# Will this change to a Trainium2 kernel pass its check?

The kernel runs 3 model parts in a row (gemma1b, dsv2, olmo1) on the 8 cores of one Trainium2 chip. It is written with Tile and Bass and kept as a source tree under src/, which a build step joins into one file. The check builds it, runs it in the instruction-level simulator with the race detector on, and compares the outputs with a reference. The source before the change passes.

## The change

~~~diff
--- a/src/gemma1b/keys.py
+++ b/src/gemma1b/keys.py
@@ -20,23 +20,23 @@
             nc.tensor.wait_ge(act.sem, counts[i])
             last = nc.tensor.matmul(b[0][:, :OWN], c.ones[:, :], m.ksq[:, i, :], start=i == 0, stop=i == 1)
         total = pe.up(last)
-        turned = entry.turn_queries(env, s, m)
         for part in range(2):
             for k in range(TILES):
                 last = nc.tensor.matmul(b[2][:, OWN * part : OWN * part + OWN], m.wv[:, k, 128 * part : 128 * part + 128], m.xgo[:, k, :], start=k == 0, stop=k == TILES - 1)
         values = pe.up(last)
+        turned = entry.turn_queries(env, s, m)
         shared = heads.share(nc, s, m.krs[:], b[7][:, :OWN], of_x)
+        root = heads.factor(nc, s, m.krs[:], b[0][:, :OWN], c.eps[:, 1:2], shared, total)
         first = norms.root(nc, s, m.rs[:], b[7][:, :OWN], c.eps[:, 4:5], (dve, shared), scale=1.0 / 1152)
         prod = m.kprod[:].rearrange("p (a b) t -> p a b t", a=2)
         terms = heads.products(nc, s, m.kraw, c.cs1, prod, raws)
         heads.sums(nc, s, m.kraw, prod, terms)
-        root = heads.factor(nc, s, m.krs[:], b[0][:, :OWN], c.eps[:, 1:2], shared, total)
-        entry.leave_queries(env, s, m, t, 0, turned)
         nc.vector.wait_ge(act.sem, root)
         dve.up(nc.vector.tensor_tensor(m.kvo[:, 0:2, :], m.kraw[:], norms.over_tiles(m.krs[:], 2), ALU.mult))
         nc.vector.wait_ge(act.sem, first)
         nc.vector.wait_ge(pe.sem, values)
         got = b[2][:, : 2 * OWN].rearrange("p (n t) -> p n t", n=2)
         s.free(dve, dve.up(nc.vector.tensor_tensor(m.kvo[:, 2:4, :], got, norms.over_tiles(m.rs[:], 2), ALU.mult)), m.kvo)
-        entry.leave_queries(env, s, m, t, 1, turned)
+        for g in range(2):
+            entry.leave_queries(env, s, m, t, g, turned)
 
~~~

## Review

The change reorders turn_queries, factor, root and leave_queries in src/gemma1b/keys.py. What does the whole file show about the order of these steps, the banks b[0], b[2], b[7] and the semaphores around them?

~~~text
$ cat -n src/gemma1b/keys.py | sed -n '1,60p'
1	from src.common import norms
2	from src.common.consts import ALU, gain
3	from src.gemma1b import entry, heads
4	from src.gemma1b.config import EARLY, OWN, TILES
5	def run(env, m, t):
6	    nc, lanes, c, b = env.nc, env.lanes, env.c, env.banks
7	    uses = [m.xgo, m.sq, m.wk0, m.wk1, m.wv, m.kprod, m.kraw, m.ksq, m.krs, m.rs, m.kvo, c.ones, c.gain, c.eps, c.cs1, *b[:4], b[7]]
8	    with lanes.section("gemma.keys", uses + entry.query_uses(env, m, t)) as s:
9	        pe, act, dve = s.pe, s.act, s.dve
10	        s.warm()
11	        ready = []
12	        for bank, part in ((b[1], 0), (b[3], 1)):
13	            for k in range(TILES):
14	                w = m.wk0[:, k, :] if k < EARLY else m.wk1[:, k - EARLY, :]
15	                last = nc.tensor.matmul(bank[:, :OWN], w[:, 128 * part : 128 * part + 128], m.xgo[:, k, :], start=k == 0, stop=k == TILES - 1)
16	            ready.append(pe.up(last))
17	        counts, raws = heads.leave(nc, s, m.ksq, m.kraw, b[1][:, :OWN], b[3][:, :OWN], gain(c, "gemma1b_g_kn"), ready)
18	        of_x = pe.up(norms.total(nc, c.ones, b[7][:, :OWN], lambda k: m.sq[:, k, :], TILES))
19	        for i in range(2):
20	            nc.tensor.wait_ge(act.sem, counts[i])
21	            last = nc.tensor.matmul(b[0][:, :OWN], c.ones[:, :], m.ksq[:, i, :], start=i == 0, stop=i == 1)
22	        total = pe.up(last)
23	        turned = entry.turn_queries(env, s, m)
24	        for part in range(2):
25	            for k in range(TILES):
26	                last = nc.tensor.matmul(b[2][:, OWN * part : OWN * part + OWN], m.wv[:, k, 128 * part : 128 * part + 128], m.xgo[:, k, :], start=k == 0, stop=k == TILES - 1)
27	        values = pe.up(last)
28	        shared = heads.share(nc, s, m.krs[:], b[7][:, :OWN], of_x)
29	        first = norms.root(nc, s, m.rs[:], b[7][:, :OWN], c.eps[:, 4:5], (dve, shared), scale=1.0 / 1152)
30	        prod = m.kprod[:].rearrange("p (a b) t -> p a b t", a=2)
31	        terms = heads.products(nc, s, m.kraw, c.cs1, prod, raws)
32	        heads.sums(nc, s, m.kraw, prod, terms)
33	        root = heads.factor(nc, s, m.krs[:], b[0][:, :OWN], c.eps[:, 1:2], shared, total)
34	        entry.leave_queries(env, s, m, t, 0, turned)
35	        nc.vector.wait_ge(act.sem, root)
36	        dve.up(nc.vector.tensor_tensor(m.kvo[:, 0:2, :], m.kraw[:], norms.over_tiles(m.krs[:], 2), ALU.mult))
37	        nc.vector.wait_ge(act.sem, first)
38	        nc.vector.wait_ge(pe.sem, values)
39	        got = b[2][:, : 2 * OWN].rearrange("p (n t) -> p n t", n=2)
40	        s.free(dve, dve.up(nc.vector.tensor_tensor(m.kvo[:, 2:4, :], got, norms.over_tiles(m.rs[:], 2), ALU.mult)), m.kvo)
41	        entry.leave_queries(env, s, m, t, 1, turned)
~~~

keys.py lines 28 to 33 show share, root, products, sums and factor in the old order, but not their engines. Which engine runs each function in heads.py, and on what does factor wait?

~~~text
$ cat -n src/gemma1b/heads.py | sed -n '1,60p'
1	from src.common.consts import ACT, ALU
2	from src.common.norms import root
3	SHARE = 256 * 1e-6 / 1152
4	def leave(nc, s, sq, raw, lo, hi, gains, ready):
5	    squared, raws = [], []
6	    for i, bank in enumerate((lo, hi)):
7	        nc.scalar.wait_ge(s.pe.sem, ready[i])
8	        squared.append(s.act.up(nc.scalar.activation(sq[:, i, :], bank, ACT.Square)))
9	        raws.append(s.act.up(nc.scalar.activation(raw[:, i, :], bank, ACT.Copy, scale=gains[:, i : i + 1])))
10	    return squared, raws
11	def products(nc, s, raw, cs, prod, counts):
12	    dve, out = s.dve, []
13	    for half, other in ((0, 1), (1, 0)):
14	        nc.vector.wait_ge(s.act.sem, counts[half])
15	        dve.up(nc.vector.tensor_tensor(prod[:, half, half, :], raw[:, half, :], cs[:, 0, :], ALU.mult))
16	        out.append(dve.up(nc.vector.tensor_tensor(prod[:, other, half, :], raw[:, half, :], cs[:, 1, :], ALU.mult)))
17	    return out[1] - 1, out[1]
18	def sums(nc, s, out, prod, counts):
19	    nc.vector.wait_ge(s.dve.sem, counts[1])
20	    s.dve.up(nc.vector.tensor_tensor(out[:, 0, :], prod[:, 0, 0, :], prod[:, 0, 1, :], ALU.subtract))
21	    return s.dve.up(nc.vector.tensor_tensor(out[:, 1, :], prod[:, 1, 1, :], prod[:, 1, 0, :], ALU.add))
22	def share(nc, s, out, of_x, ready):
23	    nc.vector.wait_ge(s.pe.sem, ready)
24	    return s.dve.up(nc.vector.tensor_scalar(out, of_x, SHARE, None, ALU.mult))
25	def factor(nc, s, out, of_head, bias, shared, ready):
26	    nc.vector.wait_ge(s.dve.sem, shared)
27	    nc.vector.wait_ge(s.pe.sem, ready)
28	    both = s.dve.up(nc.vector.tensor_tensor(out, out, of_head, ALU.add))
29	    return root(nc, s, out, out, bias, (s.dve, both))
~~~

keys.py calls turn_queries and leave_queries from entry.py. Which engines, banks, tiles and waits do these two functions use?

~~~text
$ cat -n src/gemma1b/entry.py | sed -n '1,70p'
1	from concourse import bass
2	from src.common import norms
3	from src.common.arena import half
4	from src.common.consts import ALU, EPS
5	from src.gemma1b.config import OWN, ROWS, TILES
6	def own_rows(ins, m, pid):
7	    return m.xo, ins["gemma1b_x"].rearrange("(j c) d -> c j d", c=8)[bass.ds(pid, 1), :, :].rearrange("o j d -> (o j) d"), m.xo[:OWN, :]
8	def query_rows(ins, m, pid):
9	    mine = ins["gemma1b_x"].rearrange("(s g p) d -> s p g d", s=2, p=ROWS)[bass.ds(pid % 2, 1), :, :, :]
10	    return m.xq, mine.rearrange("o p g d -> (o p) g d"), m.xq[:ROWS, :, :]
11	def _turned(nc, s, bank, rows, tokens, ident):
12	    spread = rows.rearrange("t (p k) -> t k p", k=TILES)
13	    for k in range(TILES):
14	        last = nc.tensor.transpose(half(bank)[:, tokens * k : tokens * k + tokens], spread[:, k, :], ident)
15	    return s.pe.up(last), half(bank)[:, : tokens * TILES].rearrange("p (n t) -> p n t", n=TILES)
16	def own(env, m, t):
17	    nc, c, b = env.nc, env.c, env.banks
18	    with env.lanes.section("gemma.own", [m.xo, m.xgo, m.sq, t.norm, t.norm32, c.ident, c.ones, c.eps, b[6]]) as s:
19	        dve = s.dve
20	        nc.vector.memset(c.ones[:], 1.0)
21	        for i, value in enumerate(EPS):
22	            nc.vector.memset(c.eps[:, i : i + 1], value)
23	        full, x = _turned(nc, s, b[6], m.xo[:OWN, :], OWN, c.ident[:OWN, :OWN])
24	        got = dve.up(nc.vector.tensor_scalar(t.norm32[:], t.norm[:], 1.0, None, ALU.add))
25	        nc.vector.wait_ge(dve.sem, got)
26	        nc.vector.wait_ge(s.pe.sem, full)
27	        xg = dve.up(nc.vector.tensor_tensor(m.xgo[:], x, norms.over_tokens(t.norm32[:], OWN), ALU.mult))
28	        nc.scalar.wait_ge(dve.sem, xg)
29	        s.act.up(norms.squares(nc, m.sq[:], x))
30	        s.free(dve, xg, m.xgo, t.norm32)
31	def query_uses(env, m, t):
32	    return [m.xq, m.xgq, m.sqq, t.norm32, env.c.ident, env.banks[4], env.banks[5]]
33	def turn_queries(env, s, m):
34	    return [_turned(env.nc, s, env.banks[4 + g], m.xq[:ROWS, g, :], ROWS, env.c.ident[:ROWS, :ROWS]) for g in range(2)]
35	def leave_queries(env, s, m, t, g, turned):
36	    nc, (full, x) = env.nc, turned[g]
37	    at = slice(ROWS * g, ROWS * g + ROWS)
38	    nc.vector.wait_ge(s.pe.sem, full)
39	    xg = s.dve.up(nc.vector.tensor_tensor(m.xgq[:, :, at], x, norms.over_tokens(t.norm32[:], ROWS), ALU.mult))
40	    nc.scalar.wait_ge(s.dve.sem, xg)
41	    s.act.up(norms.squares(nc, m.sqq[:, :, at], x))
42	    if g:
43	        s.free(s.dve, xg, m.xgq)
44	def residual(env, m):
45	    nc, c, b = env.nc, env.c, env.banks
46	    with env.lanes.section("gemma.residual", [m.xo, m.xt, c.ident, b[7]]) as s:
47	        for k in range(TILES):
48	            last = nc.tensor.transpose(half(b[7])[:, 48 * k : 48 * k + 48], m.xo[:OWN, 128 * k : 128 * k + 128], c.ident[:OWN, :OWN])
49	        own = s.pe.up(last)
50	        nc.vector.wait_ge(s.pe.sem, own)
51	        s.dve.up(nc.vector.tensor_copy(m.xt[:].rearrange("p n t -> p (n t)"), half(b[7])[:, 0:432]))
~~~

keys.py line 29 calls norms.root, from src/common/norms.py, with (dve, shared). What does root wait on, and on which engines do its instructions run?

~~~text
$ cat -n src/common/norms.py | sed -n '1,50p'
1	from src.common.consts import ACT
2	def squares(nc, out, src):
3	    return nc.scalar.activation(out, src, ACT.Square)
4	def total(nc, ones, bank, sq, tiles):
5	    for k in range(tiles):
6	        last = nc.tensor.matmul(bank, ones[:, :], sq(k), start=k == 0, stop=k == tiles - 1)
7	    return last
8	def root(nc, s, out, bank, bias, ready, scale=1.0):
9	    line, count = ready
10	    nc.scalar.wait_ge(line.sem, count)
11	    log = s.act.up(nc.scalar.activation(out, bank, ACT.Ln, bias=bias, scale=scale))
12	    nc.scalar.wait_ge(s.act.sem, log)
13	    return s.act.up(nc.scalar.activation(out, out, ACT.Exp, scale=-0.5))
14	def over_tiles(ap, tiles):
15	    return ap.unsqueeze(1).to_broadcast([ap.shape[0], tiles, ap.shape[1]])
16	def over_tokens(ap, tokens):
17	    return ap.unsqueeze(2).to_broadcast([ap.shape[0], ap.shape[1], tokens])
~~~

Line 8 of keys.py opens lanes.section with a list of uses, and s.pe, s.act and s.dve come from it. Where in src are section, up, free and warm defined?

~~~text
$ grep -rnE 'def (section|up|free|warm|wait|leave|begin|over_tiles)\b|^class ' src
src/gemma1b/heads.py:4:def leave(nc, s, sq, raw, lo, hi, gains, ready):
src/common/arena.py:5:class Arena:
src/common/stream.py:1:class Stream:
src/common/order.py:2:class Engine:
src/common/order.py:28:class Engines:
src/common/order.py:35:class Line:
src/common/order.py:42:    def up(self, ins):
src/common/order.py:49:class Section:
src/common/order.py:60:    def free(self, line, count, *tensors):
src/common/order.py:67:    def warm(self):
src/common/order.py:86:class Lanes:
src/common/order.py:91:    def section(self, name, uses):
src/common/env.py:5:class Env:
src/common/exchange.py:4:class Round:
src/common/norms.py:14:def over_tiles(ap, tiles):
src/build.py:43:class Module:
~~~

order.py holds Engine, Line, Section, up, free and warm. heads.sums writes m.kraw on nc.vector (lines 20 and 21) and keys.py line 36 reads it. In the old order factor's add came after sums, so root followed it; now it does not. What do Line and Section add as waits?

~~~text
$ cat -n src/common/order.py | sed -n '1,80p'
1	ENGINES = {"pe": "tensor", "act": "scalar", "dve": "vector", "pool": "gpsimd"}
2	class Engine:
3	    def __init__(self, engines, line, engine):
4	        self.engines, self.line, self.engine, self.waits = engines, line, engine, []
5	    def wait_ge(self, sem, count):
6	        if self.engines.section:
7	            self.waits.append((sem, count))
8	        else:
9	            self.engine.wait_ge(sem, count)
10	    def flush(self):
11	        for sem, count in self.waits:
12	            self.engine.wait_ge(sem, count)
13	        self.waits = []
14	    def __getattr__(self, name):
15	        op = getattr(self.engine, name)
16	        section = self.engines.section
17	        if not section or not callable(op):
18	            return op
19	        def call(*args, **kwargs):
20	            first, self.waits = self.waits[:1], self.waits[1:]
21	            self.flush()
22	            ins = op(*args, **kwargs)
23	            for sem, count in first:
24	                ins.wait_op(sem, count, "sem-ge")
25	            section.lines[self.line].touch(ins, [*args, *kwargs.values()])
26	            return ins
27	        return call if name not in ("lower_ap", "preload_act_table_set") else op
28	class Engines:
29	    def __init__(self, nc):
30	        self.nc, self.section = nc, None
31	        for line, name in ENGINES.items():
32	            setattr(self, name, Engine(self, line, getattr(nc, name)))
33	    def __getattr__(self, name):
34	        return getattr(self.nc, name)
35	class Line:
36	    def __init__(self, sem):
37	        self.sem, self.n = sem, 0
38	        self.order, self.open, self.last = {}, [], {}
39	    def touch(self, ins, operands):
40	        self.order[ins.ins.name] = at = len(self.order)
41	        self.open += [(at, x.tensor.name) for x in operands if hasattr(x, "tensor")]
42	    def up(self, ins):
43	        ins.then_inc(self.sem, 1)
44	        self.n += 1
45	        at = self.order.get(ins.ins.name, -1)
46	        self.last |= {name: self.n for i, name in self.open if i <= at}
47	        self.open = [(i, name) for i, name in self.open if i > at]
48	        return self.n
49	class Section:
50	    def __init__(self, tc, engines, name, sems, uses):
51	        self.tc, self.engines, self.name, self.uses, self.done = tc, engines, name, list(uses), {}
52	        self.lines = {e: Line(sems[e]) for e in ENGINES}
53	        self.early = set()
54	    def __enter__(self):
55	        self.pe, self.act, self.dve, self.pool = self.lines.values()
56	        self.ctx = self.tc.tile_critical(name=self.name, done=self.done)
57	        self.ctx.__enter__()
58	        self.engines.section = self
59	        return self
60	    def free(self, line, count, *tensors):
61	        self.done.setdefault((line.sem, count), []).extend(t[:] for t in tensors)
62	        self.early |= {id(t) for t in tensors}
63	    def release(self, *tensors):
64	        for line in self.lines.values():
65	            if line.n:
66	                self.free(line, line.n, *tensors)
67	    def warm(self):
68	        self.pool.up(self.tc.nc.gpsimd.nop())
69	    def __exit__(self, *exc):
70	        self.engines.section = None
71	        if exc[0] is None:
72	            for name in ENGINES.values():
73	                getattr(self.engines, name).flush()
74	            for t in self.uses:
75	                if id(t) in self.early:
76	                    continue
77	                name = t[:].tensor.name
78	                users = [line for line in self.lines.values() if name in line.last]
79	                for line in users or [line for line in self.lines.values() if line.n]:
80	                    self.done.setdefault((line.sem, line.last.get(name, line.n)), []).append(t[:])
~~~

The uses lists of keys.py and entry.py name kraw, krs, rs, kprod, kvo, xq, xgq, sqq and norm32. Where are these tiles placed in src, and which lines use or free them?

~~~text
$ grep -rnE '\b(kraw|krs|kprod|kvo|xgq|sqq|norm32)\b' src
src/gemma1b/queries.py:6:    uses = [m.xgq, m.sqq, m.wq, m.qprod, m.qraw, m.qsq, m.qt, m.rq, c.ones, c.gain, c.eps, c.csq, b[6], b[1], b[3]]
src/gemma1b/queries.py:12:                last = nc.tensor.matmul(bank[:, :Q], m.wq[:, k, 128 * part : 128 * part + 128], m.xgq[:, k, :], start=k == 0, stop=k == TILES - 1)
src/gemma1b/queries.py:21:                nc.tensor.matmul(b[3][:ROWS, 2 + g : 3 + g], m.sqq[:, k, rows], c.ones[:, 0:1], start=k == 0, stop=k == TILES - 1)
src/gemma1b/plan.py:18:    "kprod": (A + 6624, [128, 4, 48], F32),
src/gemma1b/plan.py:20:    "krs": (A + 7584, [128, 48], F32),
src/gemma1b/plan.py:21:    "kvo": (A + 7776, [128, 4, 48], BF16),
src/gemma1b/plan.py:25:    "sqq": (W + 73920, [128, 9, 192], BF16),
src/gemma1b/plan.py:26:    "xgq": (A + 20544, [128, 9, 192], BF16),
src/gemma1b/plan.py:39:    "kraw": (A + 27456, [128, 2, 48], F32),
src/gemma1b/entry.py:18:    with env.lanes.section("gemma.own", [m.xo, m.xgo, m.sq, t.norm, t.norm32, c.ident, c.ones, c.eps, b[6]]) as s:
src/gemma1b/entry.py:24:        got = dve.up(nc.vector.tensor_scalar(t.norm32[:], t.norm[:], 1.0, None, ALU.add))
src/gemma1b/entry.py:27:        xg = dve.up(nc.vector.tensor_tensor(m.xgo[:], x, norms.over_tokens(t.norm32[:], OWN), ALU.mult))
src/gemma1b/entry.py:30:        s.free(dve, xg, m.xgo, t.norm32)
src/gemma1b/entry.py:32:    return [m.xq, m.xgq, m.sqq, t.norm32, env.c.ident, env.banks[4], env.banks[5]]
src/gemma1b/entry.py:39:    xg = s.dve.up(nc.vector.tensor_tensor(m.xgq[:, :, at], x, norms.over_tokens(t.norm32[:], ROWS), ALU.mult))
src/gemma1b/entry.py:41:    s.act.up(norms.squares(nc, m.sqq[:, :, at], x))
src/gemma1b/entry.py:43:        s.free(s.dve, xg, m.xgq)
src/gemma1b/keys.py:7:    uses = [m.xgo, m.sq, m.wk0, m.wk1, m.wv, m.kprod, m.kraw, m.ksq, m.krs, m.rs, m.kvo, c.ones, c.gain, c.eps, c.cs1, *b[:4], b[7]]
src/gemma1b/keys.py:17:        counts, raws = heads.leave(nc, s, m.ksq, m.kraw, b[1][:, :OWN], b[3][:, :OWN], gain(c, "gemma1b_g_kn"), ready)
src/gemma1b/keys.py:28:        shared = heads.share(nc, s, m.krs[:], b[7][:, :OWN], of_x)
src/gemma1b/keys.py:30:        prod = m.kprod[:].rearrange("p (a b) t -> p a b t", a=2)
src/gemma1b/keys.py:31:        terms = heads.products(nc, s, m.kraw, c.cs1, prod, raws)
src/gemma1b/keys.py:32:        heads.sums(nc, s, m.kraw, prod, terms)
src/gemma1b/keys.py:33:        root = heads.factor(nc, s, m.krs[:], b[0][:, :OWN], c.eps[:, 1:2], shared, total)
src/gemma1b/keys.py:36:        dve.up(nc.vector.tensor_tensor(m.kvo[:, 0:2, :], m.kraw[:], norms.over_tiles(m.krs[:], 2), ALU.mult))
src/gemma1b/keys.py:40:        s.free(dve, dve.up(nc.vector.tensor_tensor(m.kvo[:, 2:4, :], got, norms.over_tiles(m.rs[:], 2), ALU.mult)), m.kvo)
src/schedule.py:65:        r.gather(0, g.kvo[:])
src/common/setup.py:11:    "norm32": (AT + 11552, [128, 9], F32),
~~~

heads.sums line 19 waits on s.dve.sem before an nc.vector instruction, which raises the question of order inside one engine. What do the pages in docs state about a read after a write on the same engine?

~~~text
$ grep -rnE '(same engine|same-engine|in order|in-order|pipelin|race detector|data race)' docs
(library or docs, not printed)
~~~

order.py adds no wait between two nc.vector instructions. In docs, 02-vector-engine.md lines 313 to 354 were pointed to for held instructions and same-engine reads. On which terms is a Vector instruction held until earlier ones finish, so that the kraw read may be ordered without a semaphore?

~~~text
$ cat -n docs/trainium-docs/engines/02-vector-engine.md | sed -n '311,365p'
(library or docs, not printed)
~~~

The grep in docs pointed to 01-bass.md line 203 on waits within one engine. What do the lines around it say is required for a read after a write?

~~~text
$ cat -n docs/trainium-docs/programming-models/01-bass.md | sed -n '160,215p'
(library or docs, not printed)
~~~

02-tile.md line 118 is on the body of a critical section, which is what order.py line 56 opens. Does Tile add an order between sums and the kvo product inside the section, and what does a done= entry promise to later readers of kvo and xgq?

~~~text
$ cat -n docs/trainium-docs/programming-models/02-tile.md | sed -n '114,168p'
(library or docs, not printed)
~~~

01-bass.md says that waits within one engine are often needed, and 02-tile.md that Tile puts none between the instructions of a critical section's body. heads.py lines 19 and 26 carry same-engine waits. Does the check report the kraw read of keys.py line 36 as unordered after sums?

## Verdict

1. The change moves turn_queries behind the values matmuls, factor ahead of norms.root, products and sums, and both leave_queries calls to the end of keys.py.
2. m.kraw: heads.sums writes it on nc.vector (heads.py lines 20 and 21), and keys.py line 36 reads it on nc.vector. Before, factor's add followed sums, and root on nc.scalar waited for that add's later s.dve.sem count. The wait for root therefore proved that sums had finished.
3. Now the add precedes sums, so root proves nothing about sums. keys.py discards the count that sums returns, and the wait inside sums covers products. No other wait that covers sums stands before the read. order.py adds none, and 02-tile.md says that Tile adds none between the instructions of the section's body. The products, the sums and the read use tiles over all 128 partitions, as inputs and as outputs, and no pointer scalar, so by the model in 02-vector-engine.md (lines 333 to 340) no change of start quadrant holds the read. This hazard fires.
4. Banks 4 and 5: leave_queries waits on full, then nc.scalar waits on xg (entry.py lines 38 to 41). Closed.
5. m.krs, m.rs, b[0], b[7] and b[2]: factor waits on shared and total, root on both, first on shared, and the last product on first and values. Closed.
6. Deadlock: PE waits in keys.py on act counts from leave, which precede everything moved; the other waits point to earlier instructions. Closed.
7. Releases of kvo and xgq keep the counts of their last writers. Closed.
8. The simulator likely reports the read of kraw as a data race.

Forecast: data race.

## The check

~~~text
tile_stack_gemma1b_dsv2_olmo1.py: 48 modules, 1950 lines
E   concourse.bass_interp.WorkerRaceCondition: Worker process crashed during simulation: 1 (exit code 1), 2 (exit code 1), 3 (exit code 1), 4 (exit code 1), 5 (exit code 1), 6 (exit code 1), 7 (exit code 1), 8 (exit code 1)
E   Worker 1 raised bass_rust.RaceCondition: Single-core race (core 0)
E   READ(timed_kernel/gemma_kraw_147) without proper synchronization with prior op WRITE(timed_kernel/gemma_kraw_147) which is DVE instruction #23, but this READ is only synchronized with DVE instructions through #22.
E   Prior Instruction I-483 : DVE TensorTensor wait:S[lane_dve0]>=8 out=[dt.float32@timed_kernel/gemma_kraw_147_set:[[96, 128], [1, 48]]] in=[dt.float32@timed_kernel/gemma_kprod_126_set:[[192, 128], [1, 48]], dt.float32@timed_kernel/gemma_kprod_126_set+48:[[192, 128], [1, 48]]] op=AluOpType.subtract  update:S[lane_dve0]++1 layer=timed_kernel
E   Current Instruction I-485 : DVE TensorTensor wait:S[lane_act0]>=6 out=[dt.bfloat16@timed_kernel/gemma_kvo_129_set:[[192, 128], [1, 96]]] in=[dt.float32@timed_kernel/gemma_kraw_147_set:[[96, 128], [1, 96]], dt.float32@timed_kernel/gemma_krs_128_set:[[48, 128], [0, 2], [1, 48]]] op=AluOpType.mult  update:S[lane_dve0]++1 layer=timed_kernel
E   Prior WRITE AP: PhysicalAccessPattern(ap=[[96, 128], [1, 48]], offset=0, dtype=dt.float32, dynamic_ap_info=None, memref='timed_kernel/gemma_kraw_147', memsetref='timed_kernel/gemma_kraw_147_set', shape_register=None, bass_ap=None)
E   Current READ AP: PhysicalAccessPattern(ap=[[96, 128], [1, 96]], offset=0, dtype=dt.float32, dynamic_ap_info=None, memref='timed_kernel/gemma_kraw_147', memsetref='timed_kernel/gemma_kraw_147_set', shape_register=None, bass_ap=None)
E   Shadow view of prior WRITE:103
E   Shadow view of current READ:179
E   Prior Instruction Traceback:
E     File "test_sim_stack_gemma1b_dsv2_olmo1.py", line 1161, in test_tile_stack_gemma1b_dsv2_olmo1
E       _rtest()
E     File "test_sim_stack_gemma1b_dsv2_olmo1.py", line 867, in test_tile_stack_gemma1b_dsv2_olmo1
E       _ret = tile_stack_gemma1b_dsv2_olmo1_kernel(tc, ins, outs)
E     File "src/main.py:17, in tile_stack_gemma1b_dsv2_olmo1_kernel
E       schedule__run(tc, {name: ap for name, ap in ins.items()}, outs, stack)
E     File "src/schedule.py:44, in schedule__run
E       schedule__gemma_attention(env, g, d, t)
E     File "src/schedule.py:64, in schedule__gemma_attention
E       gemma1b_keys__run(env, g, t)
E     File "src/gemma1b/keys.py:33, in gemma1b_keys__run
E       gemma1b_heads__sums(nc, s, m.kraw, prod, terms)
E     File "src/gemma1b/heads.py:20, in gemma1b_heads__sums
E       s.dve.up(nc.vector.tensor_tensor(out[:, 0, :], prod[:, 0, 0, :], prod[:, 0, 1, :], common_consts__ALU.subtract))
E     File "src/common/order.py:22, in call
E       ins = op(*args, **kwargs)
E   Current Instruction Traceback:
E     File "test_sim_stack_gemma1b_dsv2_olmo1.py", line 1161, in test_tile_stack_gemma1b_dsv2_olmo1
E       _rtest()
E     File "test_sim_stack_gemma1b_dsv2_olmo1.py", line 867, in test_tile_stack_gemma1b_dsv2_olmo1
E       _ret = tile_stack_gemma1b_dsv2_olmo1_kernel(tc, ins, outs)
E     File "src/main.py:17, in tile_stack_gemma1b_dsv2_olmo1_kernel
E       schedule__run(tc, {name: ap for name, ap in ins.items()}, outs, stack)
E     File "src/schedule.py:44, in schedule__run
E       schedule__gemma_attention(env, g, d, t)
E     File "src/schedule.py:64, in schedule__gemma_attention
E       gemma1b_keys__run(env, g, t)
E     File "src/gemma1b/keys.py:35, in gemma1b_keys__run
E       dve.up(nc.vector.tensor_tensor(m.kvo[:, 0:2, :], m.kraw[:], common_norms__over_tiles(m.krs[:], 2), common_consts__ALU.mult))
E     File "src/common/order.py:22, in call
E       ins = op(*args, **kwargs)
E   caused by RuntimeError: in instruction I-485: OpDebugInfo(OpDebugInfoData { op_name: None, tensorizer_id: None, filename: Some("tile_stack_gemma1b_dsv2_olmo1.py"), lineno: Some(86), bass_funcname: Some("common_order__Engine.__getattr__.<locals>.call"), kernel_name: Some("test_tile_stack_gemma1b_dsv2_olmo1:timed_kernel"), 
E   (The other workers' errors are in this exception's `raised`, and on stderr.)
1 failed
~~~

## Finding the cause

The check reported the kraw read at keys.py line 35 of the changed file as not ordered after heads.sums, so the answer to the question is yes. Does a wait on the count that sums returns order both writes of kraw before that read, and does the kernel then pass?

The message names I-483, the subtract of heads.sums (heads.py line 20) that writes m.kraw as DVE instruction #23, and I-485, the product at keys.py line 35 of the changed file, which reads m.kraw and waits only for lane_act0 >= 6. It is synchronized with DVE through #22. In the source before the change, factor's add came after both writes of sums on nc.vector, and norms.root on nc.scalar waited for the add's count, so the wait for root covered sums. The change moved the factor call in front of norms.root and heads.products, so root waits for an add that precedes sums. The count that heads.sums returns is discarded, and the section adds no wait within one engine.

~~~diff
--- a/src/gemma1b/keys.py
+++ b/src/gemma1b/keys.py
@@ -30,7 +30,8 @@
         first = norms.root(nc, s, m.rs[:], b[7][:, :OWN], c.eps[:, 4:5], (dve, shared), scale=1.0 / 1152)
         prod = m.kprod[:].rearrange("p (a b) t -> p a b t", a=2)
         terms = heads.products(nc, s, m.kraw, c.cs1, prod, raws)
-        heads.sums(nc, s, m.kraw, prod, terms)
+        turned_keys = heads.sums(nc, s, m.kraw, prod, terms)
+        nc.vector.wait_ge(dve.sem, turned_keys)
         nc.vector.wait_ge(act.sem, root)
         dve.up(nc.vector.tensor_tensor(m.kvo[:, 0:2, :], m.kraw[:], norms.over_tiles(m.krs[:], 2), ALU.mult))
         nc.vector.wait_ge(act.sem, first)
~~~

The product that reads m.kraw waits for the count of the second write of heads.sums as well as for root, so both writes are ordered before it. The early factor and the late query work stay as the change placed them. The check likely passes, since no other unordered access was found.

~~~text
tile_stack_gemma1b_dsv2_olmo1.py: 48 modules, 1951 lines
Relative error of output 0 in the simulator: 4.981e-03
Relative error of output 1 in the simulator: 6.575e-03
Relative error of output 2 in the simulator: 7.441e-03
1 passed
~~~

## Why

In src/gemma1b/keys.py the product into m.kvo[:, 0:2, :] reads m.kraw on nc.vector, where heads.sums also writes it. Before the change, heads.factor came after heads.sums: its add raised the DVE semaphore later than both writes, norms.root waited for that count, and the product waited for root. The change put factor ahead of sums, so root's count no longer covered them. The check raised RaceCondition: the read by I-485 was synchronized with DVE only through #22, while I-483, a write of m.kraw by sums, was #23. With one added wait on the count that sums returns, and the rest of the change kept, the kernel passed. In these runs the m.kraw read held when its waits covered the second write of sums, through root or directly, and failed when root rested on an earlier add.

Read before the verdict: src/gemma1b/keys.py:1-60, src/gemma1b/heads.py:1-60, src/gemma1b/entry.py:1-70, src/common/norms.py:1-50, src/common/order.py:1-80, docs/trainium-docs/engines/02-vector-engine.md:311-365, docs/trainium-docs/programming-models/01-bass.md:160-215, docs/trainium-docs/programming-models/02-tile.md:114-168.
